# Will this change to a Trainium2 kernel pass its check?

The kernel runs 3 model parts in a row (ast, sdxl, stablelm) on the 8 cores of one Trainium2 chip. It is written with Tile and Bass and kept as a source tree under src/, which a build step joins into one file. The check builds it, runs it in the instruction-level simulator with the race detector on, and compares the outputs with a reference. The source before the change passes.

## The change

~~~diff
--- a/src/ast/attention.py
+++ b/src/ast/attention.py
@@ -24,7 +24,7 @@
     k.loaded(f"b_o{i}", nc.vector)
     m = k.dve.tick(nc.vector.tensor_tensor(p.xb[:, :WIDTH], p.x[:, :WIDTH], p.wide_of("b_o", i), op=ALU.add))
     tally, mark = p.got["mix"]
-    k.stream.window(10, (tally, mark))
+    k.stream.window(12, (tally, mark))
     tally.wait(nc.tensor, mark)
     return project(k, p, f"ast{i}_o", p.mix_in, CHUNKS, PIECES, k.arena.banks[0:2], m)
 
--- a/src/ast/layer.py
+++ b/src/ast/layer.py
@@ -15,7 +15,7 @@
         x = p.x_in if i == 0 else p.x
         qkv(k, p, i, x, [(x[:, a:z], tally, mark) for a, z, tally, mark in pieces], fillers.pop(0))
         p.ones = zero_row(k, p.Q)
-        attend(k, p, HEADS, window=30, filler=constants if i == 0 else None)
+        attend(k, p, HEADS, window=35, filler=constants if i == 0 else None)
         if i == 1:
             sdxl.load_wide(k, ("b_o",))
         pieces = out(k, p, i)
--- a/src/ast/mlp.py
+++ b/src/ast/mlp.py
@@ -16,7 +16,7 @@
         wide=(f"b_down{i}", p.wide_of("b_down", i)),
         groups=(((0, 1), "pair"),),
         entry=lambda name, m: (f"ast{i}_up{m // CHUNKS}", m % CHUNKS, m % CHUNKS == CHUNKS - 1),
-        window=30,
+        window=36,
         on_act=2,
     )
     share(k, p, c, pieces, filler)
@@ -52,7 +52,7 @@
         k.stream.release(f"ast{i}_down{j}", m)
     tally, mark = p.got["sum"]
     tally.wait(nc.tensor, mark)
-    k.stream.window(25, (tally, mark))
+    k.stream.window(26, (tally, mark))
     for (_, _, at, cols), bank in zip(PIECES, banks):
         part = slice(at, at + cols)
         ins = nc.tensor.matmul(bank.ap[:OWN, :cols], lhsT=k.ident[:OWN, :OWN], rhs=p.sums_in[:, part], start=False, stop=True)
--- a/src/common/core.py
+++ b/src/common/core.py
@@ -10,7 +10,7 @@
         self.act = Tally(tc, "act_done")
         self.dve = Tally(tc, "dve_done")
         self.pool = Tally(tc, "pool_done")
-        self.loads, self.dram = {}, []
+        self.loads = {}
         self.arena = Arena(tc.nc)
         self.ident = self.arena.kept("ident", [P, P], BF16)
         self.idle = self.arena.kept("idle", [P, 512], BF16)
@@ -27,10 +27,6 @@
         bank.claim(nc.tensor)
         for _ in range(n):
             nc.tensor.matmul(bank.ap, lhsT=self.idle[:, :P], rhs=self.idle[:], start=True, stop=True)
-    def dram_tensor(self, name, shape):
-        t = self.nc.dram_tensor(name, shape, BF16)
-        self.dram.append(t)
-        return t
     def side(self, name, out, in_, queue=None):
         if name not in self.loads:
             self.loads[name] = Tally(self.tc, f"load_{name}")
--- a/src/common/section.py
+++ b/src/common/section.py
@@ -5,11 +5,11 @@
 @contextmanager
 def section(k, name, apart=()):
     fin = Tally(k.tc, f"done_{name}")
-    done = {(fin.sem, 1): [t[:] for t in k.arena.placed if t not in apart] + [k.arena.psum[:]] + [t[:] for t in k.dram if t not in apart]}
+    done = {(fin.sem, 1): [t[:] for t in k.arena.placed if t not in apart] + [k.arena.psum[:]]}
     k.section_done = done
     with k.tc.tile_critical(name=name, done=done):
         pool = k.nc.gpsimd
-        for t in k.arena.placed + k.dram:
+        for t in k.arena.placed + [t for t in apart if t not in k.arena.placed]:
             pool.clobber_nop([pool.lower_ap(t[:])])
         yield
         for tally in (k.pe, k.act, k.dve, k.pool):
--- a/src/schedule.py
+++ b/src/schedule.py
@@ -4,7 +4,7 @@
 from src.common.chip import rank_of
 from src.common.consts import identity
 from src.common.core import Core
-from src.common.dims import TOKENS
+from src.common.dims import BF16, TOKENS
 from src.common.norm import NormBuffers
 from src.common.section import hand_over, section
 from src.sdxl import layer as sdxl
@@ -17,8 +17,8 @@
     nc = tc.nc
     k = Core(tc, ins, outs)
     k.norm = NormBuffers(k)
-    y0_all = k.dram_tensor("y0_all", [TOKENS, 768])
-    y1_all = k.dram_tensor("y1_all", [TOKENS, 1280])
+    y0_all = nc.dram_tensor("y0_all", [TOKENS, 768], BF16)
+    y1_all = nc.dram_tensor("y1_all", [TOKENS, 1280], BF16)
     a = ast_plan.Plan(k)
     s = sdxl_plan.Plan(k, a)
     q = lm_plan.Plan(k, s)
~~~

## Review

The change takes the DRAM tensors y0_all and y1_all out of the done list that section() builds, keeps their clobbers only in the sections that have them in apart, and widens several k.stream windows. In src/schedule.py, where are y0_all and y1_all written and read, and which sections carry them in apart?

~~~text
$ cat -n src/schedule.py | sed -n '1,80p'
1	from concourse import mybir
2	from src.ast import layer as ast
3	from src.ast import plan as ast_plan
4	from src.common.chip import rank_of
5	from src.common.consts import identity
6	from src.common.core import Core
7	from src.common.dims import TOKENS
8	from src.common.norm import NormBuffers
9	from src.common.section import hand_over, section
10	from src.sdxl import layer as sdxl
11	from src.sdxl import memory
12	from src.sdxl import plan as sdxl_plan
13	from src.stablelm import layer as lm
14	from src.stablelm import plan as lm_plan
15	from src.stablelm.config import BLOCKS
16	def run(tc, ins, outs):
17	    nc = tc.nc
18	    k = Core(tc, ins, outs)
19	    k.norm = NormBuffers(k)
20	    y0_all = k.dram_tensor("y0_all", [TOKENS, 768])
21	    y1_all = k.dram_tensor("y1_all", [TOKENS, 1280])
22	    a = ast_plan.Plan(k)
23	    s = sdxl_plan.Plan(k, a)
24	    q = lm_plan.Plan(k, s)
25	    with section(k, "ast"):
26	        k.stream.add(stream_order(k, a, s, q))
27	        a.cols.load()
28	        k.stream.window(2)
29	        k.loaded("ast_cols", nc.sync)
30	        k.stream.window(30)
31	        s.cols.load()
32	        q.cols.load()
33	        q.load_angles(k)
34	        q.load_table(k)
35	        k.start_warm()
36	        identity(k)
37	        k.norm.start(k)
38	        memory.constants(k, s)
39	        def keys_values():
40	            memory.keys(k, s)
41	            memory.values(k, s)
42	        def warm():
43	            k.warm(8, k.arena.banks[5])
44	        def constants():
45	            s.cols.turn(k.arena.banks[5])
46	            lm_plan.constants(k, q, *k.arena.banks[4:6])
47	        pieces = ast.run(k, a, [warm, warm, lambda: memory.turn(k, s), keys_values], constants, s)
48	        ast.gather(k, a, y0_all)
49	        memory.send(k, s)
50	        s.load_wide(k, ("b_co", "b_down"))
51	    with section(k, "sdxl_attention", apart=(y0_all,)):
52	        pieces = sdxl.attention(k, s, a.y0, pieces, a.x_mark)
53	        hand_over(k, y0_all, "y0", ranks=(0,))
54	    store(tc, outs[0], y0_all)
55	    with section(k, "sdxl"):
56	        pieces = sdxl.rest(k, s, pieces)
57	    with section(k, "lm_heads", apart=(y1_all,)):
58	        lm.heads(k, q, pieces)
59	        sdxl.gather(k, s, y1_all)
60	        hand_over(k, y1_all, "y1", ranks=(0,))
61	    store(tc, outs[1], y1_all)
62	    with section(k, "lm_attention", apart=q.rows):
63	        lm.rest(k, q)
64	        for t in range(3):
65	            hand_over(k, q.rows[t], f"lm_y{t}", ranks=(0,))
66	        k.exchange.drain()
67	    for (first, n), rows in zip(BLOCKS, q.rows):
68	        store(tc, outs[2][first : first + n, :], rows)
69	    print("loads outside the windows:", k.stream.late)
70	def stream_order(k, a, s, q):
71	    items, early = a.items(k), s.early_items(k)
72	    def before(name, new):
73	        at = [e.name for e in items].index(name)
74	        items[at:at] = new
75	    before("ast1_k", early[:1])
76	    before("ast1_up0", early[1:])
77	    return items + sdxl_plan.weights(k) + lm_plan.weights(k)
78	def store(tc, out, src):
79	    for arm in tc.SwitchCoreId([mybir.EngineType.SP]):
80	        if rank_of(arm) == 0:
~~~

src/schedule.py shows ast.gather taking y0_all at line 48 inside section ast, whose apart is empty, and hand_over inside sdxl_attention at line 53; writers inside gather are not shown. How does src/common/section.py build done, clobber tiles and hand tensors over?

~~~text
$ cat -n src/common/section.py | sed -n '1,60p'
1	from contextlib import contextmanager
2	from src.common.dims import CORES
3	from src.common.chip import ARMS, rank_of
4	from src.common.tally import Tally
5	@contextmanager
6	def section(k, name, apart=()):
7	    fin = Tally(k.tc, f"done_{name}")
8	    done = {(fin.sem, 1): [t[:] for t in k.arena.placed if t not in apart] + [k.arena.psum[:]] + [t[:] for t in k.dram if t not in apart]}
9	    k.section_done = done
10	    with k.tc.tile_critical(name=name, done=done):
11	        pool = k.nc.gpsimd
12	        for t in k.arena.placed + k.dram:
13	            pool.clobber_nop([pool.lower_ap(t[:])])
14	        yield
15	        for tally in (k.pe, k.act, k.dve, k.pool):
16	            tally.wait(pool, tally.at)
17	        pool.sem_inc(fin.sem, 1)
18	def hand_over(k, tensor, name, ranks=range(CORES)):
19	    nc, arrived = k.nc, k.exchange.arrived(name)
20	    fin = Tally(k.tc, f"handed_{name}")
21	    for arm in nc.gpsimd.switch_core_id(n=ARMS):
22	        if rank_of(arm) in ranks:
23	            nc.gpsimd.wait_ge(arrived.sem, arrived.at)
24	    nc.gpsimd.sem_inc(fin.sem, 1)
25	    k.section_done[fin.sem, 1] = [tensor[:]]
~~~

hand_over waits for the arrivals and lists the tensor. Next the widened windows: where in src/ is window of the stream defined, and where are window and release called?

~~~text
$ grep -rnE 'window|\.release\(|stream\.|class Stream|Stream\(' src
src/sdxl/self_attention.py:35:    k.stream.window(80, (tally, mark))
src/sdxl/layer.py:13:    attend(k, p, HEADS, window=60)
src/sdxl/mlp.py:21:        window=60,
src/sdxl/mlp.py:32:    w = k.stream.use("sdxl_down")
src/sdxl/mlp.py:52:    k.stream.release("sdxl_down")
src/sdxl/memory.py:35:    w = k.stream.use("sdxl_ck")
src/sdxl/memory.py:44:    k.stream.release("sdxl_ck", m)
src/sdxl/memory.py:51:    w = k.stream.use("sdxl_cv")
src/sdxl/memory.py:56:    k.stream.release("sdxl_cv", m)
src/sdxl/cross_attention.py:16:        w = k.stream.use(f"sdxl_cq{half}")
src/sdxl/cross_attention.py:21:        k.stream.release(f"sdxl_cq{half}", m)
src/schedule.py:26:        k.stream.add(stream_order(k, a, s, q))
src/schedule.py:28:        k.stream.window(2)
src/schedule.py:30:        k.stream.window(30)
src/schedule.py:69:    print("loads outside the windows:", k.stream.late)
src/common/core.py:17:        self.stream = Stream(self)
src/common/stream.py:14:class Stream:
src/common/stream.py:36:    def window(self, kilobytes, *after):
src/common/mlp.py:4:    def __init__(self, layer, chunks, blocks, gated, pieces, eps, gain, shift, bias, wide, groups, entry, window, on_act, lands_on=()):
src/common/mlp.py:8:        self.groups, self.entry, self.window = groups, entry, window
src/common/mlp.py:42:            k.stream.window(c.window, (tally, mark))
src/common/mlp.py:50:                w = k.stream.use(entry)
src/common/mlp.py:62:                    k.stream.release(entry, mark)
src/common/attend.py:4:def attend(k, p, heads, window, filler=None):
src/common/attend.py:7:    k.stream.window(window, p.got["v"])
src/common/qkv.py:17:        w = k.stream.use(f"{s.layer}_v{entry}")
src/common/qkv.py:21:            k.stream.release(f"{s.layer}_v{entry}", m)
src/common/qkv.py:43:        w = k.stream.use(f"{s.layer}_{name}{entry}")
src/common/qkv.py:50:            k.stream.release(f"{s.layer}_{name}{entry}", m)
src/common/residual.py:6:        w = k.stream.use(f"{layer}{entry}")
src/common/residual.py:10:            k.stream.release(f"{layer}{entry}", m)
src/ast/layer.py:18:        attend(k, p, HEADS, window=30, filler=constants if i == 0 else None)
src/ast/mlp.py:19:        window=30,
src/ast/mlp.py:29:        w = k.stream.use(f"ast{i}_down{m // CHUNKS}")
src/ast/mlp.py:52:        k.stream.release(f"ast{i}_down{j}", m)
src/ast/mlp.py:55:    k.stream.window(25, (tally, mark))
src/ast/attention.py:27:    k.stream.window(10, (tally, mark))
src/stablelm/output.py:15:    w = k.stream.use("lm_o")
src/stablelm/inputs.py:31:    k.stream.window(40, *p.got["lm_h"])
src/stablelm/heads.py:5:    w = k.stream.use(f"lm_{name}")
(41 lines in all)
~~~

The grep put the stream's window method at src/common/stream.py line 36, with window calls in ast, sdxl and stablelm files. What does a window of n kilobytes issue, and what must each load wait for?

~~~text
$ cat -n src/common/stream.py | sed -n '1,73p'
1	from src.common.arena import RING
2	from src.common.dims import P
3	from src.common.tally import Tally
4	SEMAPHORES = 20
5	class Entry:
6	    def __init__(self, name, src, chunks, cols):
7	        self.name, self.src, self.chunks, self.cols = name, src, chunks, cols
8	        self.bytes = 2 * chunks * cols
9	        self.offset = self.ap = self.mark = None
10	        self.freed = None
11	class Side:
12	    def __init__(self, name, emit, size):
13	        self.name, self.emit, self.bytes = name, emit, size
14	class Stream:
15	    def __init__(self, k):
16	        self.k, self.nc = k, k.nc
17	        self.sems = [Tally(k.tc, f"load{i}") for i in range(SEMAPHORES)]
18	        self.queue, self.resident = [], []
19	        self.head = 0
20	        self.count = 0
21	        self.by_name, self.users, self.late = {}, {}, []
22	    def add(self, items):
23	        self.queue += items
24	        for e in items:
25	            assert e.name not in self.by_name, e.name
26	            self.by_name[e.name] = e
27	    def use(self, name, eng=None):
28	        e = self.by_name[name]
29	        while e.ap is None:
30	            self.late.append(self.queue[0].name)
31	            assert self._next(), f"{name}: the ring is too small for this order"
32	        e.tally.wait(eng or self.nc.tensor, e.mark)
33	        return e.ap
34	    def release(self, name, mark=None):
35	        self.by_name[name].freed = self.k.pe.at if mark is None else mark
36	    def window(self, kilobytes, *after):
37	        left = 1024 * kilobytes
38	        while self.queue and self.queue[0].bytes <= left:
39	            size = self.queue[0].bytes
40	            for tally, mark in after:
41	                tally.wait(self.nc.sync, mark)
42	            if not self._next():
43	                return
44	            left -= size
45	    def _room(self, need):
46	        at = self.head if self.head + need <= RING else 0
47	        return at, [r for r in self.resident if r.offset < at + need and r.offset + r.bytes > at]
48	    def _next(self):
49	        e = self.queue[0]
50	        if isinstance(e, Side):
51	            self.queue.pop(0)
52	            e.emit()
53	            return True
54	        at, over = self._room(e.bytes)
55	        tally = self.sems[self.count % SEMAPHORES]
56	        before = over + [r for r in self.users.get(tally, []) if r not in over]
57	        if any(r.freed is None for r in before):
58	            return False
59	        self.queue.pop(0)
60	        for r in before:
61	            self.k.pe.wait(self.nc.sync, r.freed)
62	        self.resident = [r for r in self.resident if r not in over] + [e]
63	        self.users[tally] = [e]
64	        e.offset, e.tally = at, tally
65	        flat = self.k.arena.ring[:, at // 2 : at // 2 + e.bytes // 2]
66	        e.ap = flat.rearrange("p (c m) -> p c m", c=e.chunks)
67	        e.mark = tally.tick(self.nc.sync.dma_start(out=e.ap, in_=e.src), 16)
68	        self.head = at + e.bytes
69	        self.count += 1
70	        return True
71	def rows(w, first, chunks, col=0, cols=None):
72	    cols = w.shape[-1] if cols is None else cols
73	    return w[first * P : (first + chunks) * P, col : col + cols].rearrange("(c p) m -> p c m", p=P)
~~~

src/common/stream.py shows that ring loads wait for pe marks of the overlapped or same-semaphore entries (lines 54 to 61), but Side items are emitted at lines 50 to 53 without such a check: in window() after the marks passed to it, if any, and in use() (line 31) without a mark. Where are Side items and ring entries made?

~~~text
$ grep -rnE 'Side\(|Entry\(|def items|early_items|def weights|RING|\.side\(|\.load\(|load_wide' src
src/sdxl/plan.py:11:    return [Entry(f"sdxl_{key}{i}", rows(w, 0, CHUNKS, 640 * i, 640), CHUNKS, 640) for i in range(2)]
src/sdxl/plan.py:13:    return [Entry(f"sdxl_{key}", rows(k.ins[f"sdxl_w_{key}"], 0, MEM_CHUNKS), MEM_CHUNKS, OWN_KV) for key in ("ck", "cv")]
src/sdxl/plan.py:14:def weights(k):
src/sdxl/plan.py:19:        out.append(Entry(f"sdxl_{key}", rows(k.ins[f"sdxl_w_{key}"], 0, CHUNKS), CHUNKS, OWN_HIDDEN))
src/sdxl/plan.py:20:    out.append(Entry("sdxl_down", rows(k.ins["sdxl_w_down"], 0, OWN_BLOCKS), OWN_BLOCKS, WIDTH))
src/sdxl/plan.py:59:    def early_items(self, k):
src/sdxl/plan.py:61:            Side("mem", lambda: k.side("mem", self.mem[:], k.ins["sdxl_mem"][:, :]), 4096),
src/sdxl/plan.py:64:    def load_wide(self, k, keys):
src/sdxl/plan.py:67:            k.side(f"sdxl_{key}", self.wide_of(key), k.ins[f"sdxl_{key}"][:].partition_broadcast(OWN))
src/schedule.py:27:        a.cols.load()
src/schedule.py:31:        s.cols.load()
src/schedule.py:32:        q.cols.load()
src/schedule.py:50:        s.load_wide(k, ("b_co", "b_down"))
src/schedule.py:71:    items, early = a.items(k), s.early_items(k)
src/common/arena.py:3:RING = 91 * 1024
src/common/arena.py:4:KEPT = RING
src/common/arena.py:91:        self.ring = self.put("ring", [P, RING // 2], BF16, 0)
src/common/stream.py:1:from src.common.arena import RING
src/common/stream.py:46:        at = self.head if self.head + need <= RING else 0
src/common/consts.py:27:            self.k.side(self.name, self.rows[at : at + n, :], src.rearrange("(n p) -> n p", p=P), self.k.nc.scalar)
src/ast/layer.py:20:            sdxl.load_wide(k, ("b_o",))
src/ast/plan.py:12:def weights(k):
src/ast/plan.py:17:            out.append(Entry(f"ast{i}_{key}", rows(w, 0, CHUNKS), CHUNKS, WIDTH))
src/ast/plan.py:19:        out += [Entry(f"ast{i}_up{j}", rows(up, 0, CHUNKS, WIDTH * j, WIDTH), CHUNKS, WIDTH) for j in range(2)]
src/ast/plan.py:20:        out += [Entry(f"ast{i}_down{j}", rows(down, CHUNKS * j, CHUNKS), CHUNKS, WIDTH) for j in range(2)]
src/ast/plan.py:48:    def load_wide(self, k, i, keys=WIDE_KEYS):
src/ast/plan.py:50:            k.side(f"{key}{i}", self.wide_of(key, i), k.ins[f"ast_{key}"][i, :].partition_broadcast(OWN))
src/ast/plan.py:51:    def items(self, k):
src/ast/plan.py:52:        first = [Side("x", lambda: k.side("x", self.x_in[:], k.ins["ast_x"][:, :]), 1536)]
src/ast/plan.py:54:        wide = [Side(f"ast_wide{i}{key}", lambda i=i, key=key: self.load_wide(k, i, (key,)), 1536) for i in range(LAYERS) for key in WIDE_KEYS]
src/stablelm/plan.py:9:def weights(k):
src/stablelm/plan.py:10:    return [Entry(f"lm_{key}", rows(k.ins[f"stablelm_w_{key}"], 0, CHUNKS), CHUNKS, OWN_COLS) for key in ("k", "q", "v", "o")]
src/stablelm/plan.py:57:            k.side("lm_angles", self.angles[:, i, 0:2, :], src[0 : 2 * P, :].rearrange("(c p) f -> p c f", p=P), queue)
src/stablelm/plan.py:58:            k.side("lm_angles", self.angles[: POSITIONS - 2 * P, i, 2, :], src[2 * P :, :], queue)
~~~

The grep lists the Side items, with mem and the ast wide rows among them. For sizes and order: which entries does src/ast/plan.py put in the stream, with how many bytes each, and where are the ast tiles placed?

~~~text
$ cat -n src/ast/plan.py | sed -n '1,55p'
1	from src.ast.config import CHUNKS, LAYERS, OWN_BLOCKS, WIDTH
2	from src.common.arena import KEPT, KEPT_PLAN, SHARED, SHARED_PLAN
3	from src.common.consts import Columns
4	from src.common.dims import BF16, F32, HEAD, OWN, P, TOKENS, UNIT
5	from src.common.stream import Entry, Side, rows
6	from src.common.tally import Slot
7	COLUMN_KEYS = ("g_a", "b_a", "b_q", "b_k", "g_m", "b_m", "b_up")
8	WIDE_KEYS = ("b_v", "b_o", "b_down")
9	def columns(k):
10	    parts = [(key, k.ins[f"ast_{key}"].rearrange("l n -> (l n)")) for key in COLUMN_KEYS]
11	    return Columns(k, "ast", KEPT + KEPT_PLAN["cols"][0], parts, SHARED + SHARED_PLAN["scratch"][0])
12	def weights(k):
13	    out = []
14	    for i in range(LAYERS):
15	        for key in ("k", "q", "v", "o"):
16	            w = k.ins[f"ast_w_{key}"][i]
17	            out.append(Entry(f"ast{i}_{key}", rows(w, 0, CHUNKS), CHUNKS, WIDTH))
18	        up, down = k.ins["ast_w_up"][i], k.ins["ast_w_down"][i]
19	        out += [Entry(f"ast{i}_up{j}", rows(up, 0, CHUNKS, WIDTH * j, WIDTH), CHUNKS, WIDTH) for j in range(2)]
20	        out += [Entry(f"ast{i}_down{j}", rows(down, CHUNKS * j, CHUNKS), CHUNKS, WIDTH) for j in range(2)]
21	    return out
22	class Plan:
23	    def __init__(self, k):
24	        a = k.arena
25	        self.x_in = a.put("x_in", [OWN, WIDTH], BF16, SHARED + SHARED_PLAN["PT1"][0])
26	        self.x = a.kept("x", [OWN, WIDTH], F32, tag="ast_x")
27	        self.xb = a.kept("xb", [OWN, WIDTH], F32, tag="ast_xb")
28	        self.y0 = a.put("ast_y0", [OWN, WIDTH], BF16, KEPT + KEPT_PLAN["x"][0] + 3072)
29	        self.wide = a.kept("wide", [OWN, 2 * len(WIDE_KEYS), WIDTH], BF16, tag="ast_wide")
30	        self.qT, self.kT, self.v = (a.shared(n, s, BF16, tag=f"ast_{n}") for n, s in (("qT", [P, 6, OWN]), ("kT", [P, 6, OWN]), ("v", [OWN, WIDTH])))
31	        self.Q = a.shared("Q", [P, 5 * UNIT], BF16)
32	        self.K = a.shared("K", [P, 3, TOKENS], BF16)
33	        self.V = a.shared("V", [P, 6, 3 * (HEAD + 2)], BF16)
34	        self.mixT = a.shared("mixT", [P, TOKENS], BF16, tag="ast_mixT")
35	        self.mix_in = a.kept("mix_in", [P, 10, OWN], BF16)
36	        self.maxima = (a.kept("nm2", [P, 2, 3, 2], F32), a.kept("nmb", [P, 2, 4], BF16), a.kept("recs", [P, 2, 4], F32))
37	        self.mixn = [Slot(a.shared(f"mixn{i}", [P, 3, HEAD], BF16)[:]) for i in range(2)]
38	        self.PT = [Slot(a.shared(f"PT{i}", [P, 6, UNIT], BF16)[:]) for i in range(2)]
39	        self.hT_all = a.shared("ast_hT", [P, 2, CHUNKS, OWN], BF16)
40	        self.hid = a.shared("ast_hid", [P, OWN_BLOCKS, 2 * OWN], BF16)
41	        self.acts = None
42	        self.part = a.shared("ast_part", [OWN, WIDTH], BF16)
43	        self.sums_in = a.shared("ast_sums", [OWN, WIDTH], BF16)
44	        self.got = {}
45	        self.cols = columns(k)
46	    def wide_of(self, key, layer):
47	        return self.wide[:, WIDE_KEYS.index(key) * 2 + layer, :]
48	    def load_wide(self, k, i, keys=WIDE_KEYS):
49	        for key in keys:
50	            k.side(f"{key}{i}", self.wide_of(key, i), k.ins[f"ast_{key}"][i, :].partition_broadcast(OWN))
51	    def items(self, k):
52	        first = [Side("x", lambda: k.side("x", self.x_in[:], k.ins["ast_x"][:, :]), 1536)]
53	        w = weights(k)
54	        wide = [Side(f"ast_wide{i}{key}", lambda i=i, key=key: self.load_wide(k, i, (key,)), 1536) for i in range(LAYERS) for key in WIDE_KEYS]
55	        return first + w[0:3] + wide[0:1] + w[3:4] + wide[1:3] + w[4:10] + wide[3:4] + w[10:12] + wide[4:6] + w[12:]
~~~

The ast entries are 2 x CHUNKS x WIDTH bytes. For the memory under each entry and side: which offsets does src/common/arena.py plan, and what size has the ring?

~~~text
$ cat -n src/common/arena.py | sed -n '1,80p'
1	from src.common.dims import BANK, BF16, F32, P
2	from src.common.tally import Slot
3	RING = 91 * 1024
4	KEPT = RING
5	KEPT_PLAN = dict(
6	    ident=(0, 256),
7	    cols=(256, 1024),
8	    wide=(1280, 9216),
9	    x=(10496, 5120),
10	    xb=(15616, 5120),
11	    xn=(20736, 2560),
12	    hT=(23296, 1920),
13	    mix_in=(25216, 1920),
14	    stats=(27136, 192),
15	    small=(27328, 64),
16	    nm2=(27392, 64),
17	    nmb=(27456, 64),
18	    recs=(27520, 64),
19	    onehot=(27584, 1024),
20	    nmc=(28608, 64),
21	    nmcT=(28672, 1152),
22	    kvc=(29824, 832),
23	    lm_tables=(30656, 512),
24	    lm_cos=(31168, 672),
25	    lm_sin=(31840, 672),
26	    lm_masks=(32512, 512),
27	    idle=(33024, 1024),
28	)
29	KEPT_BYTES = 34048
30	SHARED = KEPT + KEPT_BYTES
31	SHARED_PLAN = dict(
32	    qT=(0, 1920),
33	    kT=(1920, 1920),
34	    v=(3840, 2560),
35	    Q=(6400, 3840),
36	    K=(10240, 4608),
37	    V=(14848, 3840),
38	    PT0=(18688, 4608),
39	    PT1=(23296, 4608),
40	    mixT=(27904, 2304),
41	    mixn0=(30208, 384),
42	    mixn1=(30592, 384),
43	    scratch=(30976, 2304),
44	    KTc=(33280, 2560),
45	    Vc=(35840, 3840),
46	    mem=(62208, 4096),
47	    memT=(51968, 4096),
48	    q2=(21760, 3840),
49	    PTc=(39680, 3840),
50	    mix_tok=(27904, 2560),
51	    hT_all=(6400, 15360),
52	    sdxl_part=(21760, 15360),
53	    ast_hT=(39680, 2304),
54	    ast_hid=(41984, 4608),
55	    ast_part=(46592, 1536),
56	    ast_sums=(48128, 1536),
57	    sums_in=(39680, 17920),
58	    hid=(57600, 7680),
59	    act0=(65280, 768),
60	    act1=(66048, 768),
61	    lm_hT=(0, 12288),
62	    lm_xres=(12288, 1536),
63	    lm_mix_all=(13824, 10240),
64	    lm_q=(24064, 1344),
65	    lm_k=(25408, 1344),
66	    lm_t0=(26752, 1344),
67	    lm_t1=(28096, 1344),
68	    lm_spun0=(29440, 1344),
69	    lm_spun1=(30784, 1344),
70	    lm_Q=(32128, 2688),
71	    lm_K=(34816, 2688),
72	    lm_PT0=(37504, 1920),
73	    lm_PT1=(39424, 1920),
74	    lm_V=(41344, 1600),
75	    lm_mix=(42944, 1536),
76	    lm_mixT=(44480, 1280),
77	    lm_vT=(45760, 1344),
78	    lm_x_odd=(47104, 2560),
79	    lm_y=(49664, 1536),
80	    lm_rows=(51200, 12288),
~~~

The side mem lies at SHARED offset 62208, above the printed ast tiles, ending at 49664. The open DRAM hazard is y0_all and y1_all, now clobbered in one section each: which lines of the documentation speak of DRAM tensors and clobbers?

~~~text
$ grep -rnE 'dram_tensor|DRAM tensor|DRAM.*(lifetime|alloc|pool|reuse)|clobber' docs
(library or docs, not printed)
~~~

The documentation grep pointed to 02-tile.md lines 147, 170 and 180, which speak of done lists, clobbers and handshakes. What do those rules say of a tensor that its section does not name?

~~~text
$ cat -n docs/trainium-docs/programming-models/02-tile.md | sed -n '118,184p'
(library or docs, not printed)
~~~

The Tile page says that Tile warns and keeps the drains of a section with done= if that list omits a tensor written by the context. For the widened mlp windows and the release marks that a ring load trusts: in which order do src/ast/mlp.py lines call window, use and release, and which PE marks do they release with?

~~~text
$ cat -n src/ast/mlp.py | sed -n '1,65p'
1	from src.ast.config import CHUNKS, EPS, OWN_BLOCKS, PIECES
2	from src.common.dims import ALU, OWN
3	from src.common.mlp import Mlp, biased, hidden, share
4	def mlp(k, p, i, pieces, last, filler):
5	    cols = p.cols
6	    c = Mlp(
7	        f"ast{i}",
8	        CHUNKS,
9	        OWN_BLOCKS,
10	        gated=False,
11	        pieces=PIECES,
12	        eps=EPS,
13	        gain=lambda c: cols.get(("g_m", i), c),
14	        shift=lambda c: cols.get(("b_m", i), c),
15	        bias=lambda name, m: cols.get(("b_up", i), m),
16	        wide=(f"b_down{i}", p.wide_of("b_down", i)),
17	        groups=(((0, 1), "pair"),),
18	        entry=lambda name, m: (f"ast{i}_up{m // CHUNKS}", m % CHUNKS, m % CHUNKS == CHUNKS - 1),
19	        window=30,
20	        on_act=2,
21	    )
22	    share(k, p, c, pieces, filler)
23	    xb_mark = biased(k, p, c)
24	    hidden(k, p, c)
25	    sibling(k, p, i)
26	    return own(k, p, i, xb_mark, p.y0 if last else p.x)
27	def product(k, p, i, group, bank, at, cols, stop):
28	    for m in range(OWN_BLOCKS):
29	        w = k.stream.use(f"ast{i}_down{m // CHUNKS}")
30	        lhsT = p.hid[:, m, group * OWN : (group + 1) * OWN]
31	        ins = k.nc.tensor.matmul(bank.ap[:OWN, :cols], lhsT=lhsT, rhs=w[:, m % CHUNKS, at : at + cols], start=m == 0, stop=stop and m == OWN_BLOCKS - 1)
32	    return ins
33	def sibling(k, p, i):
34	    nc, ex = k.nc, k.exchange
35	    ex.sent("sum").wait(nc.vector, ex.sent("sum").at)
36	    for (_, _, at, cols), bank in zip(PIECES, k.arena.banks[0:2]):
37	        bank.claim(nc.tensor)
38	        k.pe.wait(nc.vector, k.pe.tick(product(k, p, i, 1, bank, at, cols, True)))
39	        k.dve.tick(nc.vector.tensor_copy(p.part[:, at : at + cols], bank.ap[:OWN, :cols]))
40	        bank.give(k.dve)
41	    k.dve.wait(nc.gpsimd, k.dve.at)
42	    ex.send("sum", lambda me, to: [(p.part[:], p.sums_in[:])], distances=(1,))
43	    p.got["sum"] = ex.got("sum", 1)
44	def own(k, p, i, xb_mark, x):
45	    nc, out = k.nc, []
46	    banks = k.arena.banks[2:4]
47	    for (_, _, at, cols), bank in zip(PIECES, banks):
48	        bank.claim(nc.tensor)
49	        ins = product(k, p, i, 0, bank, at, cols, False)
50	    m = k.pe.tick(ins)
51	    for j in range(2):
52	        k.stream.release(f"ast{i}_down{j}", m)
53	    tally, mark = p.got["sum"]
54	    tally.wait(nc.tensor, mark)
55	    k.stream.window(25, (tally, mark))
56	    for (_, _, at, cols), bank in zip(PIECES, banks):
57	        part = slice(at, at + cols)
58	        ins = nc.tensor.matmul(bank.ap[:OWN, :cols], lhsT=k.ident[:OWN, :OWN], rhs=p.sums_in[:, part], start=False, stop=True)
59	        k.pe.wait(nc.vector, k.pe.tick(ins))
60	        k.dve.wait(nc.vector, xb_mark)
61	        m = k.dve.tick(nc.vector.tensor_tensor(x[:, part], bank.ap[:OWN, :cols], p.xb[:, part], op=ALU.add))
62	        bank.give(k.dve)
63	        out.append((at, at + cols, k.dve, m))
64	    p.x_mark = k.dve.at
65	    return out
~~~

The release at src/ast/mlp.py line 52 follows matmuls on PE. The shared part takes c.window at line 42 and releases at line 62 according to the grep: does src/common/mlp.py release an entry with a mark of its last PE reader?

~~~text
$ cat -n src/common/mlp.py | sed -n '18,80p'
18	    for tally, mark in p.h_ready:
19	        tally.wait(nc.gpsimd, mark)
20	    if c.lands_on:
21	        ex.drain(*c.lands_on)
22	    src = out.rearrange("p c n -> p (c n)")
23	    names = {s: name for slots, name in c.groups for s in slots if s}
24	    to_slot = lambda me, to: [(src, p.hT_all[:, me ^ to].rearrange("p c n -> p (c n)"))]
25	    ex.send(c.groups[-1][1], to_slot, distances=list(names), ends=lambda d: names[d])
26	    for slots, name in c.groups:
27	        p.got[name] = ex.got(name, sum(1 for s in slots if s))
28	def biased(k, p, c):
29	    k.loaded(c.wide[0], k.nc.vector)
30	    return k.dve.tick(k.nc.vector.tensor_tensor(p.xb[:, : c.width], p.x[:, : c.width], c.wide[1], op=ALU.add))
31	def hidden(k, p, c):
32	    nc, banks = k.nc, k.arena.banks
33	    unit = 0
34	    k.warm(5, banks[5])
35	    names = ("gate", "up") if c.gated else ("up",)
36	    for tally, mark in p.h_ready:
37	        tally.wait(nc.tensor, mark)
38	    for slots, got in c.groups:
39	        tally, mark = p.got[got]
40	        tally.wait(nc.tensor, mark)
41	        if slots is c.groups[-1][0]:
42	            k.stream.window(c.window, (tally, mark))
43	        n = len(slots)
44	        cols = slice(slots[0] * OWN, (slots[-1] + 1) * OWN)
45	        for m in range(c.blocks):
46	            out = p.hid[:, m, cols]
47	            for i, name in enumerate(names):
48	                bank = banks[(len(names) * unit + i) % 6]
49	                entry, block, last = c.entry(name, m)
50	                w = k.stream.use(entry)
51	                bank.claim(nc.tensor)
52	                for j in range(c.chunks):
53	                    ins = nc.tensor.matmul(
54	                        bank.ap[:, : n * OWN].rearrange("p (r n) -> p r n", r=n),
55	                        lhsT=w[:, j, block * P : (block + 1) * P],
56	                        rhs=p.hT_all[:, slots[0] : slots[-1] + 1, j, :],
57	                        start=j == 0,
58	                        stop=j == c.chunks - 1,
59	                    )
60	                mark = k.pe.tick(ins)
61	                if last and slots is c.groups[-1][0]:
62	                    k.stream.release(entry, mark)
63	                bias, src = c.bias(name, m), bank.ap[:, : n * OWN]
64	                if i == 0:
65	                    act = p.acts[unit % 2] if c.gated else None
66	                    k.pe.wait(nc.scalar, mark)
67	                    if c.gated:
68	                        act.claim(nc.scalar)
69	                    a = k.act.tick(nc.scalar.activation(act.ap[:, : n * OWN] if c.gated else out, src, ACTF.Gelu_apprx_tanh, bias=bias))
70	                    bank.give(k.act)
71	                else:
72	                    k.pe.wait(nc.vector, mark)
73	                    k.act.wait(nc.vector, a)
74	                    k.dve.tick(nc.vector.scalar_tensor_tensor(out, src, bias, act.ap[:, : n * OWN], ALU.add, ALU.mult))
75	                    bank.give(k.dve)
76	                    act.give(k.dve)
77	            unit += 1
78	    nc.scalar.preload_act_table(ACTF.Exp)
79	    for tally in (k.act, k.dve):
80	        tally.wait(nc.tensor, tally.at)
~~~

The release in src/common/mlp.py follows a matmul on PE too. For the tracked order of y0: what does gather in src/ast/layer.py do with y0_all?

~~~text
$ cat -n src/ast/layer.py | sed -n '1,27p'
1	from src.ast.attention import out, qkv
2	from src.ast.config import HEADS, LAYERS, WIDTH
3	from src.ast.mlp import mlp
4	from src.common.attend import attend
5	from src.common.consts import clear_qk, zero_row
6	from src.common.dims import CORES, OWN
7	def run(k, p, fillers, constants, sdxl):
8	    nc = k.nc
9	    clear_qk(k, p.Q, p.K, p.V)
10	    loaded = k.loaded("x", nc.vector)
11	    pieces = [(0, 384, *loaded), (384, WIDTH, *loaded)]
12	    p.x_mark = k.dve.tick(nc.vector.tensor_copy(p.x[:, :WIDTH], p.x_in[:]))
13	    p.cols.turn(k.arena.banks[0])
14	    for i in range(LAYERS):
15	        x = p.x_in if i == 0 else p.x
16	        qkv(k, p, i, x, [(x[:, a:z], tally, mark) for a, z, tally, mark in pieces], fillers.pop(0))
17	        p.ones = zero_row(k, p.Q)
18	        attend(k, p, HEADS, window=30, filler=constants if i == 0 else None)
19	        if i == 1:
20	            sdxl.load_wide(k, ("b_o",))
21	        pieces = out(k, p, i)
22	        pieces = mlp(k, p, i, pieces, i == LAYERS - 1, fillers.pop(0))
23	    return pieces
24	def gather(k, p, y0_all):
25	    k.dve.wait(k.nc.gpsimd, p.x_mark)
26	    k.exchange.send("y0", lambda me, to: [(p.y0[:, :], y0_all[me * OWN : (me + 1) * OWN, :])] if to == 0 else [])
27	    k.exchange.got("y0", CORES)
~~~

gather writes y0_all at line 26 of src/ast/layer.py, inside section ast. Ring hazards close on marks; the kept drain in section ast stays open, since no compiler source was printed. Does the changed kernel pass the check?

## Verdict

1. The change widens four ast windows and stops naming y0_all and y1_all in sections whose apart omits them.
2. Ring reuse: stream.py lines 54 to 61 make a load wait for the freed PE mark of each overlapped or same-semaphore entry, whatever the window. The releases in common/mlp.py 62 and ast/mlp.py 52 follow matmuls on PE. No ring bytes or load count lose their wait.
3. Side items have no such wait. mem lies at SHARED 62208 to 66304; ast tiles printed end at 49664, so an early load meets no live ast tile. The ast wide rows have separate slots, and the b_v1 row precedes ast1_v in the order.
4. Blocking: sync waits for marks emitted earlier, and the order of the stream is fixed, so a wider window likely adds no cycle.
5. y0_all: previously section ast listed and clobbered it; now its first clobber is in sdxl_attention, although ast/layer.py line 26 writes it inside ast. The store still depends on hand_over, which waits for the arrivals and lists the tensor. y1_all is clobbered, gathered and handed over in lm_heads.
6. The greatest risk, left open: by the Tile page, Tile warns and keeps the drains of a section with done= if that list omits a tensor written by the context, which likely holds for section ast and y0_all. That likely adds order, and no ast wait seen needs a later section. Likely outcome: passes.

Forecast: passes.

## The check

~~~text
tile_stack_ast_sdxl_stablelm.py: 37 modules, 2005 lines
Relative error of output 0 in the simulator: 3.789e-03
Relative error of output 1 in the simulator: 4.638e-03
Relative error of output 2 in the simulator: 4.653e-03
1 passed
~~~

## What the pass rests on

The changed kernel passes, with relative errors of 3.789e-03, 4.638e-03 and 4.653e-03 on the outputs, though the printed lines do not show why. The section code now clobbers apart tensors outside the arena, here y0_all in sdxl_attention. Without that clobber, does the store of outs[0] still follow the arrivals?

In the changed src/common/section.py the clobber of apart tensors makes section sdxl_attention a user of y0_all, whose sends are issued in section ast. hand_over waits on gpsimd for arrived_y0 and lists y0_all at handed_y0, but Tile makes the store wait for a listed value only if the body uses the tensor. Without the clobber, the store on sync in src/schedule.py should depend on section ast alone, which does not wait for the arrivals. It should read y0_all on rank 0 while remote writes are unordered with it: likely a data race.

~~~diff
--- a/src/common/section.py
+++ b/src/common/section.py
@@ -9,7 +9,7 @@
     k.section_done = done
     with k.tc.tile_critical(name=name, done=done):
         pool = k.nc.gpsimd
-        for t in k.arena.placed + [t for t in apart if t not in k.arena.placed]:
+        for t in k.arena.placed:
             pool.clobber_nop([pool.lower_ap(t[:])])
         yield
         for tally in (k.pe, k.act, k.dve, k.pool):
~~~

The check should fail with a data race: the race detector likely reports RaceCondition on y0_all on worker 1, between remote DMA writes of the y0 send and the sync store that reads y0_all for output 0.

~~~text
tile_stack_ast_sdxl_stablelm.py: 37 modules, 2005 lines
E   concourse._compat.FailWithoutRetryException: tile_critical(done=...) section critical_6450_sdxl_attention (traced at src/common/section.py:10): no instruction of the body reads or writes y0_all: name an access that no operand shows in a keepalive_nop (read) or clobber_nop (write) before it
1 failed
~~~

## Why

In the changed src/common/section.py, section sdxl_attention clobbers y0_all on gpsimd, and hand_over lists y0_all at semaphore handed_y0. That clobber is the body's access to the listed tensor: with it the kernel passed; without it the build refused the section, because no instruction of the body read or wrote y0_all. The runs do not isolate whether the clobber orders the store of output 0 behind the arrivals, nor the effect of the widened windows.

The try slipped in taking the listing without the clobber as accepted but without effect, so that the store would depend on section ast alone; in fact the build stopped, and no race was tested.

In these runs, sdxl_attention with y0_all listed by hand_over held with its clobber of y0_all and was refused without it.

Read before the verdict: src/schedule.py:1-80, src/common/section.py:1-60, src/common/stream.py:1-73, src/ast/plan.py:1-55, src/common/arena.py:1-80, docs/trainium-docs/programming-models/02-tile.md:118-184, src/ast/mlp.py:1-65, src/common/mlp.py:18-80, src/ast/layer.py:1-27.
